# Will this change to a Trainium2 kernel pass its check?

The kernel runs 3 model parts in a row (w2v, aftf, olmo1) on the 8 cores of one Trainium2 chip. It is written with Tile and Bass and kept as a source tree under src/, which a build step joins into one file. The check builds it, runs it in the instruction-level simulator with the race detector on, and compares the outputs with a reference. The source before the change passes.

## The change

~~~diff
--- a/src/aftf/mlp.py
+++ /dev/null
@@ -1,28 +0,0 @@
-from src.aftf import config as c
-from src.common.kit import ACT, P
-from src.common.matmul import accumulate
-def swap_in(k):
-    h = k.sb("a_h2")
-    k.exchange.swap(h[:, 1].rearrange("p a j -> p (a j)"), h[:, 0].rearrange("p a j -> p (a j)"), h[:])
-def up(k, f, ring):
-    x, w, bias = k.sb("a_h2"), k.stream.get(f"a_up{f // 4}"), k.params["aftf"].col(k, "aftf_b_mup")
-    ps, at = ring.next()[:, 0, : 2 * c.OWN], f % 4 * P
-    accumulate(k, ps, [(w[:, a, at : at + P], x[:, :, a, :]) for a in range(8)])
-    hid = k.sb("a_hid")[:, f].rearrange("p s j -> p (s j)")
-    k.nc.scalar.activation(hid, ps, ACT.Gelu_apprx_tanh, bias=bias[:, f : f + 1])
-    if f % 4 == 3:
-        k.stream.free(f"a_up{f // 4}")
-def down(k, f, acc):
-    w, hid = k.stream.get(f"a_down{f // 4}"), k.sb("a_hid")[:, f].rearrange("p s j -> p (s j)")
-    for d in range(8):
-        acc.add(k, d, w[:, f % 4, d * P : d * P + P], hid, last=f == c.TILES - 1)
-    if f % 4 == 3:
-        k.stream.free(f"a_down{f // 4}")
-def swap_out(k, acc):
-    away, back = k.sb("a_away"), k.sb("a_back")
-    beside = acc.rows[:, :, :, c.OWN :]
-    k.nc.vector.tensor_copy(acc.like(away[:]), beside)
-    k.exchange.swap(back[:].rearrange("p a j -> p (a j)"), away[:].rearrange("p a j -> p (a j)"), back[:])
-def add_back(k, acc):
-    acc.add_columns(k, k.sb("a_back"))
-
--- a/src/aftf/outproj.py
+++ b/src/aftf/outproj.py
@@ -15,7 +15,7 @@
             acc.add(k, d, w[:, r % 4, d * 128 : d * 128 + 128], k.sb("a_mixed")[:, r, :], last=r == 7)
     k.stream.free("a_o0", "a_o1")
 def norm(k, acc, banks, idle):
-    t, out = k.params["aftf"], k.sb("a_h2")[:, 0]
+    t, out = k.params["aftf"], k.sb("a_mlp_h")[:, 0]
     gain, bias = t.col(k, "aftf_g_m"), t.col(k, "aftf_b_m")
     column_norm(k, "a_ln", acc.all, out, c.EPS, banks, like=acc.like, gain=gain, bias=bias, idle=idle)
     acc.add_bias(k, "aftf_b_mdown")
--- a/src/aftf/plan.py
+++ b/src/aftf/plan.py
@@ -1,4 +1,5 @@
 from src.aftf import config as c
+from src.common import mlp
 from src.common.arena import Region
 from src.common.kit import BF16, F32, P
 from src.common.norm import column_work
@@ -29,22 +30,16 @@
         r("a_mix", (P, 8, n), BF16, MIX, OUT),
         r("a_mix_own", (P, 8, n), BF16, c.OPENED, OUT),
         r("a_mixed", (P, 8, n), BF16, OUT, OUT),
-        r("a_h2", (P, 2, 8, n), BF16, OUT, 99),
-        r("a_hid", (P, c.TILES, 2, n), BF16, MLP, MLP),
-        r("a_away", (P, 8, n), BF16, MLP, HAND),
-        r("a_back", (P, 8, n), BF16, OUT, 99),
+        *mlp.regions("a_mlp", n, c.TILES, (OUT, HAND), (MLP, HAND)),
         r("y1T", (P, 8, n), BF16, HAND, 24),
         r("y1_rows", (P, c.WIDTH), BF16, HAND, 24),
     ]
 def loads(ins):
     cols = lambda name: ins[name].rearrange("(a p) f -> p a f", p=P)
-    four, eight = [P, 4, 1024], [P, 8, 512]
+    four = [P, 4, 1024]
     out = []
     for x in "kvqo":
         w = cols("aftf_w_" + x)
         out += [Load(f"a_{x}{i}", tuple(four), [(0, four, w[:, 4 * i : 4 * i + 4, :])]) for i in range(2)]
-    up, down = cols("aftf_w_mup"), cols("aftf_w_mdown")
-    out += [Load(f"a_up{i}", tuple(eight), [(0, eight, up[:, :, 512 * i : 512 * i + 512])]) for i in range(4)]
-    out += [Load(f"a_down{i}", tuple(four), [(0, four, down[:, 4 * i : 4 * i + 4, :])]) for i in range(4)]
-    return out
+    return out + mlp.loads("a", ins["aftf_w_mup"], ins["aftf_w_mdown"])
 
--- a/src/common/matmul.py
+++ b/src/common/matmul.py
@@ -7,7 +7,7 @@
         each, pitch = 8 // tile.shape[1], pitch or n
         self.n, self.each, self.begun = n, each, set()
         self.rows = tile[:, :, : each * pitch].rearrange("p b (e t) -> p b e t", e=each)
-        self.all = self.rows[:, :, :, :n]
+        self.all, self.beside = self.rows[:, :, :, :n], self.rows[:, :, :, n:]
     def like(self, ap):
         return ap.rearrange("p (b e) t -> p b e t", e=self.each)
     def add(self, k, i, stationary, moving, last=False):
--- a/src/common/mlp.py
+++ b/src/common/mlp.py
@@ -1,32 +1,55 @@
-from src.common.kit import ACT, P
+from src.common.arena import Region
+from src.common.kit import ACT, BF16, P
 from src.common.matmul import accumulate
 from src.common.stream import Load
 BLOCK = 512
-BLOCKS = 8
-def mlp_loads(tag, w_up, w_down):
+def loads(tag, w_up, w_down):
     up = w_up.rearrange("(a p) f -> p a f", p=P)
     down = w_down.rearrange("(a p) f -> p a f", p=P)
-    ups = [(f"{tag}_up{b}", [P, 8, BLOCK], up[:, :, b * BLOCK : b * BLOCK + BLOCK]) for b in range(BLOCKS)]
-    downs = [(f"{tag}_down{b}", [P, 4, 1024], down[:, 4 * b : 4 * b + 4, :]) for b in range(BLOCKS)]
-    return [Load(name, tuple(shape), [(0, shape, source)]) for name, shape, source in ups + downs]
-class Mlp:
-    def __init__(self, k, tag, x, hid, b_up, acc, ring, frees):
-        self.k, self.tag, self.x, self.hid, self.b_up, self.acc, self.ring = k, tag, x, hid, b_up, acc, ring
-        self.frees = frees
-    def up(self, f):
-        k, n, at, name = self.k, self.x.shape[2], f % 4 * P, f"{self.tag}_up{f // 4}"
-        w, ps = k.stream.get(name), self.ring.next()[:, 0, :n]
-        accumulate(k, ps, [(w[:, a, at : at + P], self.x[:, a, :]) for a in range(8)])
-        k.nc.scalar.activation(self.hid[:, f, :], ps, ACT.Gelu_apprx_tanh, bias=self.b_up[:, f : f + 1])
+    blocks = range(w_up.shape[1] // BLOCK)
+    out = [(f"{tag}_up{b}", [P, 8, BLOCK], up[:, :, b * BLOCK : b * BLOCK + BLOCK]) for b in blocks]
+    out += [(f"{tag}_down{b}", [P, 4, 1024], down[:, 4 * b : 4 * b + 4, :]) for b in blocks]
+    return [Load(name, tuple(shape), [(0, shape, source)]) for name, shape, source in out]
+def regions(name, n, tiles, opened, work):
+    return [
+        Region(name + "_h", (P, 2, 8, n), BF16, *opened),
+        Region(name + "_back", (P, 8, n), BF16, *opened),
+        Region(name + "_hid", (P, tiles, 2, n), BF16, *work),
+        Region(name + "_away", (P, 8, n), BF16, *work),
+    ]
+class PairMlp:
+    def __init__(self, k, name, tag, b_up, frees=True):
+        self.k, self.name, self.tag, self.b_up, self.frees = k, name, tag, b_up, frees
+        self.h, self.hid = k.sb(name + "_h"), k.sb(name + "_hid")
+        self.tiles, self.n = self.hid.shape[1], self.hid.shape[3]
+    def swap_in(self):
+        flat = lambda side: self.h[:, side].rearrange("p a j -> p (a j)")
+        self.k.exchange.swap(flat(1), flat(0), self.h[:])
+    def up(self, f, ring):
+        k, at, name = self.k, f % 4 * P, f"{self.tag}_up{f // 4}"
+        w, ps = k.stream.get(name), ring.next()[:, 0, : 2 * self.n]
+        accumulate(k, ps, [(w[:, a, at : at + P], self.h[:, :, a, :]) for a in range(8)])
+        out = self.hid[:, f].rearrange("p s j -> p (s j)")
+        k.nc.scalar.activation(out, ps, ACT.Gelu_apprx_tanh, bias=self.b_up[:, f : f + 1])
         if self.frees and f % 4 == 3:
             k.stream.free(name)
-    def down(self, f):
+    def down(self, f, acc, side=None):
         k, name = self.k, f"{self.tag}_down{f // 4}"
-        w = k.stream.get(name)
+        w, hid = k.stream.get(name), self.hid[:, f]
+        moving = hid.rearrange("p s j -> p (s j)") if side is None else hid[:, side, :]
         for d in range(8):
-            self.acc.add(k, d, w[:, f % 4, d * P : d * P + P], self.hid[:, f, :], last=f == 31)
-        if self.frees and f % 4 == 3:
+            acc.add(k, d, w[:, f % 4, d * P : d * P + P], moving, last=f == self.tiles - 1)
+        if self.frees and f % 4 == 3 and side != 1:
             k.stream.free(name)
-    def calls(self):
-        return [lambda f=f: self.up(f) for f in range(32)] + [lambda f=f: self.down(f) for f in range(32)]
+    def swap_out(self, partial, like):
+        away, back = self.k.sb(self.name + "_away"), self.k.sb(self.name + "_back")
+        self.k.nc.vector.tensor_copy(like(away[:]), partial)
+        flat = lambda tile: tile[:].rearrange("p a j -> p (a j)")
+        self.k.exchange.swap(flat(back), flat(away), back[:])
+    def add_back(self, acc):
+        acc.add_columns(self.k, self.k.sb(self.name + "_back"))
+    def ups(self, ring):
+        return [lambda f=f: self.up(f, ring) for f in range(self.tiles)]
+    def downs(self, acc, side=None):
+        return [lambda f=f: self.down(f, acc, side) for f in range(self.tiles)]
 
--- a/src/main.py
+++ b/src/main.py
@@ -11,8 +11,8 @@
 from src.olmo1 import plan as olmo1_plan
 from src.w2v import config as wc
 from src.w2v import plan as w2v_plan
-BEHIND = {"heads": "w_down1", "values": "a_o1", "mixed": "a_up1", "normed": "o_gate3"}
-SLOTS = [(0, 99)] * 17 + [(4, 11)] * 4
+BEHIND = {"heads": "a_k1", "mixed": "a_up1", "normed": "o_gate3"}
+SLOTS = [(0, 99)] * 17
 SBUF_BYTES = 207 * 1024
 def input_shard_spec():
     return wc.SPLIT | ac.SPLIT | oc.SPLIT
--- a/src/schedule.py
+++ b/src/schedule.py
@@ -1,18 +1,18 @@
 from src.aftf import enter as a_enter
 from src.aftf import handover as a_hand
 from src.aftf import mix as a_mix
-from src.aftf import mlp as a_mlp
 from src.aftf import near
 from src.aftf import outproj as a_out
-from src.aftf import config as ac
 from src.common import consts, exchange, params
 from src.common.arena import BankRing
-from src.common.mlp import Mlp
+from src.common.matmul import Columns
+from src.common.mlp import PairMlp
 from src.common.norm import ROOT_SET
 from src.common.order import Filler
 from src.common.warm import warm
 from src.olmo1 import down, enter as o_enter, fold, gateup, reduce
 from src.olmo1 import config as oc
+from src.w2v import config as c_w
 from src.w2v import handover, load, norm_in, outproj, pipeline
 GELU_SET, EXP_SET, SILU_SET = "gelu_apprx_tanh_and_others", "exp_and_others", "silu_and_others"
 def run(k):
@@ -20,10 +20,11 @@
     with exchange.opened(k, ["mix_own"], 2):
         first(k)
         attention(k, ring)
-    with exchange.opened(k, ["a_k_all", "a_v_all", "a_mix_own"], 4, [k.images[0][:, :]]):
+    received = ["w_a_h", "w_a_back", "w_b_h", "w_b_back", "a_k_all", "a_v_all", "a_mix_own"]
+    with exchange.opened(k, received, 8, [k.images[0][:, :]]):
         late = w2v(k, ring)
         acc = aftf_mix(k, ring, late)
-    with exchange.opened(k, ["a_h2", "a_back", "o_n_all", "o_recv"], 14, [image[:, :] for image in k.images]):
+    with exchange.opened(k, ["a_mlp_h", "a_mlp_back", "o_n_all", "o_recv"], 14, [image[:, :] for image in k.images]):
         olmo1(k, ring, aftf_mlp(k, ring, acc, late))
 def first(k):
     nc = k.nc
@@ -49,64 +50,75 @@
     norm_in.turn_own(k, ring((0, 1)))
     for i, name in enumerate(("w2v", "aftf", "olmo1")):
         k.params[name].turn(k, 2 + i)
-    accs = {"a": outproj.begin(k, "a", k.arena.bank(5)), "b": outproj.begin(k, "b", k.arena.bank(6, 2))}
+    accs = {"a": outproj.begin(k, "a", k.arena.bank(4, 2), pitch=128), "b": outproj.begin(k, "b", k.arena.bank(6, 2))}
     for part in "ab":
         outproj.project(k, part, accs[part], 0)
     warm(k, 2, 6)
     outproj.project(k, "a", accs["a"], 1)
     between = Filler([lambda: outproj.project(k, "b", accs["b"], 1), lambda: warm(k, 2, 5), lambda: warm(k, 2, 6)])
-    outproj.norm(k, "a", accs["a"], ring((3, 4)), on_act=True, idle=lambda: between.take(1))
+    outproj.norm(k, "a", accs["a"], ring((3, 1)), on_act=True, idle=lambda: between.take(1))
     k.stream.free("w_o0", "w_o1")
     k.nc.scalar.preload_act_table_set(GELU_SET)
     b_up = k.params["w2v"].col(k, "w2v_b_up")
-    part_a = Filler(Mlp(k, "w", k.sb("h2T_a"), k.sb("hidT_a"), b_up, accs["a"], ring((0, 1, 2)), frees=False).calls())
-    outproj.norm(k, "b", accs["b"], ring((3, 4)), on_act=False, idle=lambda: part_a.take(8))
-    k.stream.add_late()
-    part_a.take(4)
-    near.turn(k, ring((3, 4)))
+    parts = {part: PairMlp(k, f"w_{part}", "w", b_up, frees=part == "b") for part in "ab"}
+    parts["a"].swap_in()
+    accs["a"].add_bias(k, "w2v_b_down")
+    near.turn(k, ring((0, 2)))
+    part_a = Filler(parts["a"].ups(ring((0, 1, 2))))
+    outproj.norm(k, "b", accs["b"], ring((3,)), on_act=False, idle=lambda: part_a.take(5))
+    k.nc.scalar.copy(accs["b"].like(k.sb("r1_b")[:]), accs["b"].all)
+    parts["b"].swap_in()
+    part_a.add(parts["a"].downs(accs["a"]))
     part_a.take()
+    parts["a"].swap_out(accs["a"].beside, accs["a"].like)
+    acc_b = [Columns(k.arena.bank(6, 2), c_w.PARTS["b"][0]) for _ in range(2)]
+    ups, downs = Filler(parts["b"].ups(ring((2, 3)))), Filler(parts["b"].downs(acc_b[1], 1))
+    ups.take(5)
+    parts["a"].add_back(accs["a"])
     handover.columns(k, accs["a"], k.sb("a_in")[:])
-    part_b = Mlp(k, "w", k.sb("h2T_b"), k.sb("hidT_b"), b_up, accs["b"], ring((3, 4)), frees=True).calls()
+    def turn_back():
+        parts["b"].swap_out(acc_b[1].all, acc_b[1].like)
+        acc_b[0].add_bias(k, "w2v_b_down")
     def finish():
-        handover.columns(k, accs["b"], k.sb("y0T_b")[:])
+        parts["b"].add_back(acc_b[0])
+        handover.columns(k, acc_b[0], k.sb("y0T_b")[:], k.sb("r1_b")[:])
         handover.rows(k, "b", k.sb("y0T_b"), ring((3,)))
-    return Filler(part_b[:32]), Filler(part_b[32:]), finish
+    downs.add([turn_back, *parts["b"].downs(acc_b[0], 0), finish])
+    return ups, downs
 def aftf_mix(k, ring, late):
-    ups, downs, _ = late
-    rows = Filler([lambda: handover.rows(k, "a", k.sb("a_in"), ring((2,))), lambda: handover.send(k, "a"), lambda: None])
-    a_enter.norm(k, ring((0, 1)), idle=lambda: (ups.take(4), rows.take(1)))
+    ups, downs = late
+    rows = Filler([lambda: handover.rows(k, "a", k.sb("a_in"), ring((4,))), lambda: handover.send(k, "a"), lambda: None])
+    a_enter.norm(k, ring((0, 1)), idle=lambda: (ups.take(3), rows.take(1)))
     a_enter.send(k, "k", k.arena.bank(0))
-    a_enter.send(k, "v", k.arena.bank(1), "values")
-    ups.take(10)
+    a_enter.send(k, "v", k.arena.bank(1))
+    ups.take()
     k.nc.scalar.preload_act_table_set(EXP_SET)
     acc = a_out.begin(k, k.arena.bank(0, 2))
     a_mix.heavy(k)
     downs.take(6)
-    a_mix.turn(k, ring((5, 2)))
-    downs.take(2)
-    a_mix.weigh(k, ring((5, 2)))
+    a_mix.turn(k, ring((4, 5)))
+    downs.take(3)
+    a_mix.weigh(k, ring((4, 5)))
     Filler(a_enter.query_calls(k, k.arena.bank(2))).take()
     k.nc.scalar.preload_act_table_set(GELU_SET)
-    downs.take(6)
+    downs.take(8)
     return acc
 def aftf_mlp(k, ring, acc, late):
-    ups, downs, finish = late
+    _, downs = late
     a_out.project(k, acc)
-    a_out.norm(k, acc, ring((2, 5)), idle=lambda: ups.take(4))
-    a_mlp.swap_in(k)
-    ups.take()
+    a_out.norm(k, acc, ring((2, 5)), idle=lambda: downs.take(2))
+    pair = PairMlp(k, "a_mlp", "a", k.params["aftf"].col(k, "aftf_b_mup"))
+    pair.swap_in()
     downs.take(9)
-    mlp_ring = ring((2, 5, 3))
-    for f in range(ac.TILES):
-        a_mlp.up(k, f, mlp_ring)
+    for call in pair.ups(ring((2, 5, 4))):
+        call()
     folds = Filler(fold.calls(k, "o_gate0", "o_up0", "o_gate1", "o_up1"))
-    for f in range(ac.TILES):
-        a_mlp.down(k, f, acc)
+    for call in pair.downs(acc):
+        call()
         folds.take(1)
-    a_mlp.swap_out(k, acc)
+    pair.swap_out(acc.beside, acc.like)
     downs.take()
-    finish()
-    a_mlp.add_back(k, acc)
+    pair.add_back(acc)
     a_hand.columns(k, acc)
     return folds
 def olmo1(k, ring, folds):
--- a/src/w2v/config.py
+++ b/src/w2v/config.py
@@ -12,8 +12,11 @@
     "b": (96, ((0, 0, 40, 0), (1, 0, 40, 40), (1, 64, 80, 80)), 64),
 }
 OWN = 160
+HIDDEN = INNER // 2
+INNER_TILES = HIDDEN // 128
 SPLIT = {name: (None, ("core_b", "hbm")) for name in ("w2v_w_q", "w2v_w_k", "w2v_w_v")}
 SPLIT |= {name: (("core_b", "hbm"),) for name in ("w2v_b_q", "w2v_b_k", "w2v_b_v")}
+SPLIT |= {"w2v_w_up": (None, "hbm"), "w2v_b_up": ("hbm",), "w2v_w_down": ("hbm", None)}
 FIRST_VECTORS = [("w2v_g_a", WIDTH), ("w2v_b_a", WIDTH), ("w2v_b_q", 256), ("w2v_b_k", 256)]
-VECTORS = [("w2v_g_m", WIDTH), ("w2v_b_m", WIDTH), ("w2v_b_up", INNER)]
+VECTORS = [("w2v_g_m", WIDTH), ("w2v_b_m", WIDTH), ("w2v_b_up", HIDDEN)]
 
--- a/src/w2v/handover.py
+++ b/src/w2v/handover.py
@@ -1,7 +1,10 @@
-from src.common.kit import BF16, P
+from src.common.kit import ALU, BF16, P
 from src.w2v import config as c
-def columns(k, acc, out):
-    k.nc.vector.tensor_copy(acc.like(out), acc.all)
+def columns(k, acc, out, residual=None):
+    if residual is None:
+        k.nc.vector.tensor_copy(acc.like(out), acc.all)
+    else:
+        k.nc.vector.tensor_tensor(acc.like(out), acc.all, acc.like(residual), op=ALU.add)
 def rows(k, part, y, ring):
     n, ps = c.PARTS[part][0], ring.next(BF16)
     for a in range(8):
--- a/src/w2v/outproj.py
+++ b/src/w2v/outproj.py
@@ -1,8 +1,8 @@
 from src.common.matmul import Columns
 from src.common.norm import column_norm
 from src.w2v import config as c
-def begin(k, part, tile):
-    acc = Columns(tile, c.PARTS[part][0])
+def begin(k, part, tile, pitch=None):
+    acc = Columns(tile, c.PARTS[part][0], pitch)
     acc.add_bias(k, "w2v_b_o")
     acc.add_columns(k, k.sb(f"xT_{part}"))
     return acc
@@ -19,8 +19,7 @@
 def norm(k, part, acc, banks, on_act, idle=None):
     t = k.params["w2v"]
     column_norm(
-        k, f"w_ln_{part}", acc.all, k.sb(f"h2T_{part}")[:], c.EPS, banks, like=acc.like,
+        k, f"w_ln_{part}", acc.all, k.sb(f"w_{part}_h")[:, 0], c.EPS, banks, like=acc.like,
         gain=t.col(k, "w2v_g_m"), bias=t.col(k, "w2v_b_m"), on_act=on_act, idle=idle,
     )
-    acc.add_bias(k, "w2v_b_down")
 
--- a/src/w2v/plan.py
+++ b/src/w2v/plan.py
@@ -1,6 +1,6 @@
+from src.common import mlp
 from src.common.arena import Region
 from src.common.kit import BF16, F32, P
-from src.common.mlp import mlp_loads
 from src.common.norm import column_work
 from src.common.stream import Load
 from src.w2v import config as c
@@ -15,8 +15,7 @@
             r(f"xT_{part}", (P, 8, n), BF16, OUT, OUT),
             r(f"mix_{part}", (P, c.PAIRS, 4, n), BF16, OUT, OUT),
             *column_work(f"w_ln_{part}", n, (OUT, OUT)),
-            r(f"h2T_{part}", (P, 8, n), BF16, OUT, LAST[part]),
-            r(f"hidT_{part}", (P, 32, n), BF16, MLP, LAST[part]),
+            *mlp.regions(f"w_{part}", n, c.INNER_TILES, (OUT, LAST[part]), (MLP, LAST[part])),
             r(f"y0_rows_{part}", (P, c.WIDTH), BF16, ROWS[part], 20),
         ]
     return parts + [
@@ -35,6 +34,7 @@
         *(r(f"mix_rows{i}", (P, c.TILES, P), BF16, ATTN, ATTN) for i in range(2)),
         r("mixT", (P, c.PAIRS, c.HALF), BF16, ATTN, OUT),
         r("mix_own", (P, c.PAIRS, 8, c.OWN_HALF), BF16, LOAD, OUT),
+        r("r1_b", (P, 8, c.PARTS["b"][0]), F32, OUT, LATE),
         r("y0T_b", (P, 8, c.PARTS["b"][0]), BF16, LATE, LATE),
     ]
 def loads(ins):
@@ -44,5 +44,5 @@
     v = Load("w_v", tuple(half), [(0, half, cols("w2v_w_v"))])
     out = cols("w2v_w_o")
     o = [Load(f"w_o{i}", (P, 4, 1024), [(0, [P, 4, 1024], out[:, 4 * i : 4 * i + 4, :])]) for i in range(2)]
-    return [qk, v, *o, *mlp_loads("w", ins["w2v_w_up"], ins["w2v_w_down"])]
+    return [qk, v, *o, *mlp.loads("w", ins["w2v_w_up"], ins["w2v_w_down"])]
 
~~~

## Review

The diff replaces h2T_a, h2T_b, hidT_a and hidT_b with regions from mlp.regions whose lifetimes come from OUT, MLP and LAST, and adds r1_b from OUT to LATE. Starting from that hunk of src/w2v/plan.py: which phase numbers do OUT, MLP, LATE, LAST and ROWS hold, and which tiles share those phases?

~~~text
$ cat -n src/w2v/plan.py | sed -n '1,50p'
1	from src.common.arena import Region
2	from src.common.kit import BF16, F32, P
3	from src.common.mlp import mlp_loads
4	from src.common.norm import column_work
5	from src.common.stream import Load
6	from src.w2v import config as c
7	LOAD, NORM, ATTN, OUT, MLP, HAND = range(6)
8	LATE = 15
9	LAST, ROWS = {"a": MLP, "b": LATE}, {"a": 10, "b": LATE}
10	def regions():
11	    r = Region
12	    parts = []
13	    for part, (n, _, _) in c.PARTS.items():
14	        parts += [
15	            r(f"xT_{part}", (P, 8, n), BF16, OUT, OUT),
16	            r(f"mix_{part}", (P, c.PAIRS, 4, n), BF16, OUT, OUT),
17	            *column_work(f"w_ln_{part}", n, (OUT, OUT)),
18	            r(f"h2T_{part}", (P, 8, n), BF16, OUT, LAST[part]),
19	            r(f"hidT_{part}", (P, 32, n), BF16, MLP, LAST[part]),
20	            r(f"y0_rows_{part}", (P, c.WIDTH), BF16, ROWS[part], 20),
21	        ]
22	    return parts + [
23	        r("x_seg", (P, c.TILES, c.WIDTH), BF16, LOAD, NORM),
24	        r("x_own", (P, 2, c.WIDTH), BF16, LOAD, OUT),
25	        r("row_stats", (P, c.TILES, 4, 6), F32, NORM, NORM),
26	        r("hT", (P, 8, c.HALF), BF16, NORM, ATTN),
27	        r("b_v_wide", (P, 256), BF16, LOAD, ATTN),
28	        r("qT", (P, c.PAIRS, c.HALF), BF16, NORM, ATTN),
29	        r("kT", (P, c.PAIRS, c.HALF), BF16, NORM, ATTN),
30	        r("values", (P, c.TILES, c.HEADS, c.HEAD), BF16, ATTN, ATTN),
31	        r("neg_max", (P, c.HEADS * c.TILES), F32, ATTN, ATTN),
32	        r("sums", (P, c.HEADS * c.TILES), F32, ATTN, ATTN),
33	        *(r(f"weights{i}", (P, c.HALF), BF16, ATTN, ATTN) for i in range(4)),
34	        *(r(f"pT{i}", (P, c.TILES, c.HALF), BF16, ATTN, ATTN) for i in range(2)),
35	        *(r(f"mix_rows{i}", (P, c.TILES, P), BF16, ATTN, ATTN) for i in range(2)),
36	        r("mixT", (P, c.PAIRS, c.HALF), BF16, ATTN, OUT),
37	        r("mix_own", (P, c.PAIRS, 8, c.OWN_HALF), BF16, LOAD, OUT),
38	        r("y0T_b", (P, 8, c.PARTS["b"][0]), BF16, LATE, LATE),
39	    ]
40	def loads(ins):
41	    cols = lambda name: ins[name].rearrange("(a p) f -> p a f", p=P)
42	    half = [P, 8, 256]
43	    qk = Load("w_qk", (P, 2, 8 * 256), [(0, half, cols("w2v_w_q")), (2048, half, cols("w2v_w_k"))])
44	    v = Load("w_v", tuple(half), [(0, half, cols("w2v_w_v"))])
45	    out = cols("w2v_w_o")
46	    o = [Load(f"w_o{i}", (P, 4, 1024), [(0, [P, 4, 1024], out[:, 4 * i : 4 * i + 4, :])]) for i in range(2)]
47	    return [qk, v, *o, *mlp_loads("w", ins["w2v_w_up"], ins["w2v_w_down"])]
~~~

OUT is 3, MLP 4, LATE 15; line 17 gives w_ln work OUT to OUT, while LAST is MLP for part a and LATE for part b. The changed schedule still interleaves norm b with part a's ups. The diff imports Region from src/common/arena.py: how does that file place regions by phase, and what orders two regions on the same bytes?

~~~text
$ cat -n src/common/arena.py | sed -n '1,75p'
1	import random
2	from dataclasses import dataclass
3	from src.common.kit import F32, P
4	BANK = 2048
5	BANKS = 8
6	_GRAIN = 64
7	@dataclass(frozen=True)
8	class Region:
9	    name: str
10	    shape: tuple
11	    dtype: object
12	    first: int
13	    last: int
14	    @property
15	    def bytes(self):
16	        size = 2 if self.dtype.name == "bfloat16" else 4
17	        for n in self.shape[1:]:
18	            size *= n
19	        return -(-size // _GRAIN) * _GRAIN
20	def _first_fit(order):
21	    placed, at = [], {}
22	    for r in order:
23	        start = 0
24	        for low, high, first, last in placed:
25	            if first <= r.last and r.first <= last:
26	                if start + r.bytes <= low:
27	                    break
28	                start = max(start, high)
29	        at[r.name] = start
30	        placed.append((start, start + r.bytes, r.first, r.last))
31	        placed.sort()
32	    return at, max(high for _, high, _, _ in placed)
33	def plan_offsets(regions, limit):
34	    dice, best = random.Random(1), None
35	    for attempt in range(400):
36	        spread = attempt and 1.5
37	        order = sorted(regions, key=lambda r: (r.last - r.first < 90, -r.bytes * (1 + spread * dice.random()), r.first))
38	        at, top = _first_fit(order)
39	        if top <= limit:
40	            return at
41	        best = min(best or top, top)
42	    live = {s: sum(r.bytes for r in regions if r.first <= s <= r.last) for s in range(100)}
43	    full = sorted(live, key=live.get)[-1]
44	    raise AssertionError(f"arena: the best plan takes {best} of {limit} bytes; stage {full} alone holds {live[full]}")
45	class Arena:
46	    def __init__(self, tc, stack, regions, limit):
47	        names = [r.name for r in regions]
48	        assert len(set(names)) == len(names), "arena: a name is taken twice"
49	        self.regions = {r.name: r for r in regions}
50	        self.offsets = plan_offsets(regions, limit)
51	        self.sbuf = stack.enter_context(tc.sbuf_pool(name="arena", bufs=1))
52	        self.psum = stack.enter_context(tc.psum_pool(name="banks", bufs=1))
53	        self.tiles = {}
54	    @property
55	    def top(self):
56	        return max(self.offsets[r.name] + r.bytes for r in self.regions.values())
57	    def tile(self, name):
58	        if name not in self.tiles:
59	            r = self.regions[name]
60	            self.tiles[name] = self.sbuf.tile(list(r.shape), r.dtype, offset=self.offsets[name], tag=name, name=name)
61	        return self.tiles[name]
62	    def fresh(self, name, tag):
63	        r = self.regions[name]
64	        return self.sbuf.tile(list(r.shape), r.dtype, offset=self.offsets[name], tag=tag, name=tag)
65	    def bank(self, first, count=1, dtype=F32):
66	        per = BANK // (2 if dtype.name == "bfloat16" else 4)
67	        tag = f"bank{first}x{count}_{dtype.name}"
68	        return self.psum.tile([P, count, per], dtype, offset=first * BANK, tag=tag, name=tag)
69	class BankRing:
70	    def __init__(self, arena, starts, count=1, dtype=F32):
71	        self.arena, self.starts, self.count, self.dtype, self.turn = arena, starts, count, dtype, 0
72	    def next(self, dtype=None):
73	        first = self.starts[self.turn % len(self.starts)]
74	        self.turn += 1
75	        return self.arena.bank(first, self.count, dtype or self.dtype)
~~~

Regions may share bytes when phases do not meet; sb caches a tile at first call, bank makes a new tile per call. Open: the two bank(6, 2) tiles made together in schedule.py but used second first; w_a_hid made before norm b runs; ring((3,)) of one bank; swap counts. Following column_norm from the diff: how many banks does it hold at once, and which tiles are made when?

~~~text
$ cat -n src/common/norm.py | sed -n '1,70p'
1	from src.common.consts import EPSILON
2	from src.common.arena import Region
3	from src.common.kit import ACT, ALU, BF16, F32, I32, P
4	from src.common.matmul import accumulate
5	ROOT_SET = "natural_log_exp_and_others"
6	ROOT_MAGIC, ROOT_STEP, ROOT_SCALE = 0x5F1FFFF9, 2.38924456, -0.703952253
7	def inverse_root(k, out, var, eps):
8	    k.nc.scalar.activation(out, var, ACT.Ln, bias=k.sb(EPSILON[eps])[:])
9	    k.nc.scalar.activation(out, out, ACT.Exp, scale=-0.5)
10	def inverse_root_dve(k, y, var, eps, work):
11	    (v, t), nc = work, k.nc
12	    nc.vector.tensor_scalar(v, var, eps, None, op0=ALU.add)
13	    guess = y.bitcast(I32)
14	    nc.vector.tensor_scalar(guess, v.bitcast(I32), 1, -1, op0=ALU.logical_shift_right, op1=ALU.bitwise_xor)
15	    nc.vector.tensor_scalar_add_int(guess, guess, ROOT_MAGIC + 1)
16	    for factor, summand in ((None, -ROOT_STEP), (-0.5 * ROOT_SCALE**2, 1.5)):
17	        nc.vector.tensor_tensor(t, y, y, op=ALU.mult)
18	        if factor is None:
19	            nc.vector.tensor_tensor(t, t, v, op=ALU.mult)
20	        else:
21	            nc.vector.scalar_tensor_tensor(t, v, factor, t, op0=ALU.mult, op1=ALU.mult)
22	        nc.vector.scalar_tensor_tensor(y, t, summand, y, op0=ALU.add, op1=ALU.mult)
23	def row_stats(k, x, stats):
24	    rows = x.shape[0]
25	    for half in range(2):
26	        k.nc.vector.bn_stats(stats[:rows, half, :], x[:, half * 512 : half * 512 + 512])
27	    k.nc.vector.bn_aggr(stats[:rows, 2, 0:2], stats[:rows, 0:2, :])
28	def row_norm(k, x, eps, stats, on_act):
29	    nc, rows = k.nc, x.shape[0]
30	    mean, var, scale, shift = stats[:rows, 2, 0:1], stats[:rows, 2, 1:2], stats[:rows, 3, 0:1], stats[:rows, 3, 1:2]
31	    inverse_root(k, scale, var, eps)
32	    nc.vector.scalar_tensor_tensor(shift, mean, -1.0, scale, op0=ALU.mult, op1=ALU.mult)
33	    if on_act:
34	        nc.scalar.activation(x, x, ACT.Identity, bias=shift, scale=scale)
35	    else:
36	        nc.vector.tensor_scalar(x, x, scale, shift, op0=ALU.mult, op1=ALU.add)
37	def column_work(tag, n, life):
38	    return [
39	        Region(tag + "_b", (P, 8, n), BF16, *life),
40	        Region(tag + "_cen", (P, 8, n), F32, *life),
41	        Region(tag + "_gained", (P, 8, n), F32, *life),
42	        Region(tag + "_sq", (P, 8, n), BF16, *life),
43	        Region(tag + "_rstd", (P, 3, n), F32, *life),
44	    ]
45	def column_norm(k, tag, x, out, eps, banks, copy=None, like=lambda ap: ap, gain=None, bias=None, on_act=False, idle=None):
46	    nc, n, idle = k.nc, out.shape[2], idle or (lambda: None)
47	    cen, gained, sq, roots = (k.sb(f"{tag}_{part}")[:] for part in ("cen", "gained", "sq", "rstd"))
48	    rstd, full = roots[:, 0, :], [P, 8, n]
49	    ones, shape = k.sb("mean_of_1024"), list(x.shape)
50	    wide = lambda ap: (ap.unsqueeze(1) if len(shape) == 3 else ap.unsqueeze(1).unsqueeze(1)).to_broadcast(shape)
51	    in_psum = copy is None
52	    if in_psum:
53	        copy = k.sb(tag + "_b")[:]
54	        nc.scalar.copy(like(copy), x)
55	    idle()
56	    mean = banks.next()[:, 0, :n]
57	    accumulate(k, mean, [(ones[:], copy[:, i, :]) for i in range(8)])
58	    idle()
59	    if in_psum:
60	        nc.vector.tensor_copy(rstd, mean)
61	        mean = rstd
62	    nc.vector.tensor_tensor(like(cen), x, wide(mean), op=ALU.subtract)
63	    nc.scalar.activation(sq, cen, ACT.Square)
64	    if gain is not None:
65	        nc.vector.tensor_tensor(gained, cen, gain.unsqueeze(2).to_broadcast(full), op=ALU.mult)
66	        cen = gained
67	    var = banks.next()[:, 0, :n]
68	    accumulate(k, var, [(ones[:], sq[:, i, :]) for i in range(8)])
69	    idle()
70	    if on_act:
~~~

Starting from k.exchange.swap and exchange.opened in the diff: src/common/exchange.py is imported in src/schedule.py, so which of its lines define the swap, the opening, the semaphores and the counts of the exchange?

~~~text
$ grep -rnE 'def |semaphore|sem\b|wait_ge|\.swap\(|opened\(' src/common/exchange.py
8:def opened(k, regions, exchanges, others=()):
14:    def __init__(self, k, cc):
16:    def gather(self, dst, src, pattern, name=None):
18:    def scatter(self, dst, src, pattern, name=None):
20:    def _broadcast(self, dst, src, name, **how):
21:        sem = self.sems.pop(0)
22:        inc = self.cc.remote_dma_broadcast_einops(dst, src, remote_sem=sem, **how)
23:        self.cc.wait_inc(sem, inc, acquire=[dst, *self.k.stream.waiting(name)])
25:    def to_rank0(self, moves, whole):
26:        sem = self.sems.pop(0)
33:                    slots[rank], src, remote_sem=sem, pid=target.pnc, routing_id=target.rid, dma_engine_mask=engines[rank]
36:                self.cc.wait_inc(sem, len(moves) * sum(mask.bit_count() for mask in engines), acquire=[whole])
37:    def store(self, i, *part):
40:    def swap(self, dst, src, whole):
41:        sem, count = self.sems.pop(0), 0
47:            self.cc.remote_dma(dst, src, remote_sem=sem, pid=target.pnc, routing_id=target.rid, dma_engine_mask=engines)
48:        self.cc.wait_inc(sem, count, acquire=[whole])
50:    def _chip_of(arm):
~~~

The banks answer: column_norm copies mean out before it takes var, so ring((3,)) holds one bank at a time there. Its work tiles are first made by sb inside norm b, after PairMlp has made w_a_hid and w_b_hid. The exchange lines show one semaphore per swap. Following sbuf_pool from arena.py: where does Tile decide what a tile placed over another's offset waits for?

~~~text
$ grep -rnE 'overlap|released|release\(|def tile\(|offset.*tag|slot' lib/concourse/tile.py
(library or docs, not printed)
~~~

Those lines did not show the wait of a placed tile; line 55 of lib/concourse/tile.py points to a module of slot turns. The open hazards are w_a_hid over the w_ln_b work, two tiles of bank 6 used in reverse order of making, and swap counts. Following sbuf_pool and offset in arena.py: which pages say what a tile over another's bytes does, and what a later use of the older tile does?

~~~text
$ grep -rnE '(offset=|overlapping|same (bytes|slot|tag)|older tile|earlier tile|bufs=1).{0,200}' docs
(library or docs, not printed)
~~~

The grep pointed to docs/trainium-docs/programming-models/02-tile.md lines 48 to 65: tiles with offsets may overlap, Tile adds waits based on earlier written tiles, and one instruction reading one tile and writing another on its bytes deadlocks. Does the order come from making the tile or from its first write, and what happens to later use of the older tile, as for acc_b[0]?

~~~text
$ cat -n docs/trainium-docs/programming-models/02-tile.md | sed -n '44,67p'
(library or docs, not printed)
~~~

Line 48 answers: a tile's first write, not its making, waits for the last use of tiles written earlier on its bytes. So reverse making of acc_b alone does no harm, but w_ln_b work placed under w_a_hid could: ups come in norm b's idle, before later w_ln_b writes. From regions in src/aftf/plan.py and src/w2v/plan.py: which other regions, phases and sizes decide first-fit placement?

~~~text
$ grep -rnE '\br\(f?"|Region\(|[^_]regions\(\)|column_work\(|range\([0-9]+\)$|(HALF|PAIRS|TILES|OWN|OPENED|HEADS|HEAD|WIDTH|TOKENS|ROWS)\b.* = ' src
src/olmo1/config.py:1:TOKENS, WIDTH, INNER = 256, 2048, 8192
src/olmo1/config.py:2:OWN = 32
src/olmo1/config.py:4:OPENED = 13
src/olmo1/config.py:6:TILES = INNER // 8 // 128
src/olmo1/plan.py:6:ENTER, GATHER, GATE, DOWN, REDUCE, OUT = range(18, 24)
src/olmo1/plan.py:7:def regions():
src/olmo1/plan.py:10:        *column_work("o_ln", n, (ENTER, ENTER)),
src/olmo1/plan.py:11:        r("o_n", (P, 8, n), BF16, ENTER, GATHER),
src/olmo1/plan.py:12:        r("o_n_all", (P, 8, 8, n), BF16, c.OPENED, GATE),
src/olmo1/plan.py:13:        *(r(f"o_scaled{i}", (P, 256), F32, 14, GATE) for i in range(4)),
src/olmo1/plan.py:14:        *(r(f"o_silu{i}", (P, c.TOKENS), F32, GATE, GATE) for i in range(2)),
src/olmo1/plan.py:15:        r("o_hid", (P, c.TILES, c.TOKENS), BF16, GATE, DOWN),
src/olmo1/plan.py:16:        *(r(f"o_part{i}", (P, c.WIDTH // 2), BF16, DOWN, REDUCE) for i in range(4)),
src/olmo1/plan.py:17:        r("o_recv", (P, 4, 8, P), BF16, c.OPENED, REDUCE),
src/olmo1/plan.py:18:        r("o_res", (P, 4, P), BF16, ENTER, REDUCE),
src/olmo1/plan.py:19:        r("y2", (P, 4, P), BF16, REDUCE, OUT),
src/main.py:23:    regions = [*consts.regions(), *params.row_regions(), *Stream.regions(SLOTS), *w2v_plan.regions(), *aftf_plan.regions(), *olmo1_plan.regions()]
src/main.py:25:        regions += table.regions()
src/common/params.py:4:ROWS = {"w2v_b_o": 0, "w2v_b_down": 32, "aftf_b_o": 64, "aftf_b_mdown": 96}
src/common/params.py:6:    return [Region("bias_rows", (P, 1024), BF16, 0, 99)]
src/common/params.py:21:            Region(self.name + "_rows", (P, P), BF16, 0, 3),
src/common/params.py:22:            Region(self.name + "_cols", (P, self.rows), F32, *self.life),
src/common/norm.py:37:def column_work(tag, n, life):
src/common/norm.py:39:        Region(tag + "_b", (P, 8, n), BF16, *life),
src/common/norm.py:40:        Region(tag + "_cen", (P, 8, n), F32, *life),
src/common/norm.py:41:        Region(tag + "_gained", (P, 8, n), F32, *life),
src/common/norm.py:42:        Region(tag + "_sq", (P, 8, n), BF16, *life),
src/common/norm.py:43:        Region(tag + "_rstd", (P, 3, n), F32, *life),
src/common/stream.py:21:        return [Region(f"slot{i}", (P, SLOT), BF16, *life) for i, life in enumerate(lives)]
src/common/consts.py:5:def regions():
src/common/consts.py:7:        Region("identity", (P, P), BF16, *ALWAYS),
src/common/consts.py:8:        Region("ones", (P, 512), BF16, *ALWAYS),
src/common/consts.py:9:        Region("mean_of_1024", (P, P), BF16, *ALWAYS),
src/common/consts.py:10:        Region("by_owner", (P, P), BF16, *ALWAYS),
src/common/consts.py:11:        Region("identity_f32", (P, P), F32, 0, 0),
src/common/consts.py:12:        *(Region(name, (P, 1), F32, *ALWAYS) for name in EPSILON.values()),
src/aftf/config.py:1:TOKENS, WIDTH, INNER = 512, 1024, 4096
src/aftf/config.py:2:OWN = 64
src/aftf/config.py:4:TILES = HIDDEN // 128
src/aftf/config.py:6:OPENED = 3
(100 lines in all)
~~~

The regions show that Stream slots are placed by the same first fit, so dropping the four slots of (4, 11) in SLOTS frees bytes in phase 4, where w_a_hid could now land under w_ln_b. The Region lines of src/aftf were cut short. Following src/aftf/config.py and plan.py of the diff: which aftf regions live in phases 3 and 4, with which sizes?

~~~text
$ grep -rnE '^ +\*?\(?r\(f?"|column_work\("|^[A-Z][A-Za-z, _]* = ' src/aftf
src/aftf/config.py:1:TOKENS, WIDTH, INNER = 512, 1024, 4096
src/aftf/config.py:2:OWN = 64
src/aftf/config.py:3:HIDDEN = INNER // 2
src/aftf/config.py:4:TILES = HIDDEN // 128
src/aftf/config.py:5:EPS = 1e-05
src/aftf/config.py:6:OPENED = 3
src/aftf/config.py:7:ALL = ("core_a", "core_b", "hbm")
src/aftf/config.py:8:SPLIT = {"aftf_b_k": (ALL,), "aftf_b_v": (ALL,), "aftf_b_mup": ("hbm",), "aftf_w_mup": (None, "hbm"), "aftf_w_mdown": ("hbm", None)}
src/aftf/config.py:9:VECTORS = [
src/aftf/plan.py:6:LOAD, NEAR = 0, 4
src/aftf/plan.py:7:ENTER, PROJECT, MIX, OUT, MLP, HAND = range(10, 16)
src/aftf/plan.py:11:        r("pos", (P, 4, 512), BF16, LOAD, NEAR),
src/aftf/plan.py:12:        r("mask", (P, 4, 512), BF16, LOAD, NEAR),
src/aftf/plan.py:13:        r("pos_max", (P, 4), F32, LOAD, NEAR),
src/aftf/plan.py:14:        r("nearT", (P, 4, 512), BF16, NEAR, MIX),
src/aftf/plan.py:15:        r("a_in", (P, 8, n), BF16, 4, 20),
src/aftf/plan.py:16:        *column_work("a_ln", n, (ENTER, MLP)),
src/aftf/plan.py:17:        r("a_h", (P, 8, n), BF16, ENTER, OUT),
src/aftf/plan.py:18:        r("a_k", (P, 8, n), F32, PROJECT, MIX),
src/aftf/plan.py:19:        r("a_v", (P, 8, n), BF16, PROJECT, MIX),
src/aftf/plan.py:20:        r("a_q", (P, 8, n), F32, PROJECT, OUT),
src/aftf/plan.py:21:        r("a_half_b_q", (P, 8), F32, PROJECT, OUT),
src/aftf/plan.py:22:        r("a_k_all", (P, 8, n), F32, c.OPENED, MIX),
src/aftf/plan.py:23:        r("a_v_all", (P, 8, n), BF16, c.OPENED, MIX),
src/aftf/plan.py:24:        r("a_top", (P, 3), F32, MIX, MIX),
src/aftf/plan.py:25:        r("a_heavyT", (P, 512), BF16, MIX, MIX),
src/aftf/plan.py:26:        r("a_hvT", (P, 512), BF16, MIX, MIX),
src/aftf/plan.py:27:        r("a_heavy_rows", (P, 4, 256), BF16, MIX, MIX),
src/aftf/plan.py:28:        r("a_inv", (P, 512), F32, MIX, MIX),
src/aftf/plan.py:29:        r("a_mix", (P, 8, n), BF16, MIX, OUT),
src/aftf/plan.py:30:        r("a_mix_own", (P, 8, n), BF16, c.OPENED, OUT),
src/aftf/plan.py:31:        r("a_mixed", (P, 8, n), BF16, OUT, OUT),
src/aftf/plan.py:32:        r("a_h2", (P, 2, 8, n), BF16, OUT, 99),
src/aftf/plan.py:33:        r("a_hid", (P, c.TILES, 2, n), BF16, MLP, MLP),
src/aftf/plan.py:34:        r("a_away", (P, 8, n), BF16, MLP, HAND),
src/aftf/plan.py:35:        r("a_back", (P, 8, n), BF16, OUT, 99),
src/aftf/plan.py:36:        r("y1T", (P, 8, n), BF16, HAND, 24),
src/aftf/plan.py:37:        r("y1_rows", (P, c.WIDTH), BF16, HAND, 24),
~~~

Region sizes of part a and part b and of the ATTN tiles depend on constants of src/w2v/config.py, which the diff changes. Which values do HALF, PAIRS, TILES, HEADS, HEAD, OWN_HALF and PARTS hold there?

~~~text
$ grep -rnE '^[A-Z][A-Za-z_, ]* = |^ +"[ab]":' src/w2v/config.py
1:TOKENS, WIDTH, INNER = 1280, 1024, 4096
2:HALF = 640
3:TILES = 5
4:HEAD = 64
5:HEADS, PAIRS = 4, 2
6:CHUNKS = ((0, 3), (3, 2))
7:OWN_HALF = 80
8:EPS = 1e-05
9:SCALE = 0.125
10:PARTS = {
11:    "a": (64, ((0, 40, 80, 0), (1, 40, 64, 40)), 0),
12:    "b": (96, ((0, 0, 40, 0), (1, 0, 40, 40), (1, 64, 80, 80)), 64),
14:OWN = 160
15:SPLIT = {name: (None, ("core_b", "hbm")) for name in ("w2v_w_q", "w2v_w_k", "w2v_w_v")}
17:FIRST_VECTORS = [("w2v_g_a", WIDTH), ("w2v_b_a", WIDTH), ("w2v_b_q", 256), ("w2v_b_k", 256)]
18:VECTORS = [("w2v_g_m", WIDTH), ("w2v_b_m", WIDTH), ("w2v_b_up", INNER)]
~~~

The constants give w_a_hid 16*2*64*2 = 4096 bytes in phase 4, nearT 4*512*2 = 4096 in 4 to 12, w_ln_b_cen and w_ln_b_gained 8*96*4 = 3072 each in phase 3; first-fit order likely puts them on shared bytes just above the permanent regions. From SLOTS and SBUF_BYTES in src/main.py: which limit does the plan get, and does Tile keep the traced order?

~~~text
$ cat -n src/main.py | sed -n '14,62p'
14	BEHIND = {"heads": "w_down1", "values": "a_o1", "mixed": "a_up1", "normed": "o_gate3"}
15	SLOTS = [(0, 99)] * 17 + [(4, 11)] * 4
16	SBUF_BYTES = 207 * 1024
17	def input_shard_spec():
18	    return wc.SPLIT | ac.SPLIT | oc.SPLIT
19	def tile_stack_w2v_aftf_olmo1_kernel(tc, ins, outs):
20	    k = Kit(tc, ins, outs)
21	    vectors = {"w2v_first": wc.FIRST_VECTORS, "w2v": wc.VECTORS, "aftf": ac.VECTORS, "olmo1": oc.VECTORS}
22	    k.params = {name: Table(name, listed, (0, 99)) for name, listed in vectors.items()}
23	    regions = [*consts.regions(), *params.row_regions(), *Stream.regions(SLOTS), *w2v_plan.regions(), *aftf_plan.regions(), *olmo1_plan.regions()]
24	    for table in k.params.values():
25	        regions += table.regions()
26	    with ExitStack() as stack:
27	        k.arena = Arena(tc, stack, regions, SBUF_BYTES)
28	        loads = [*w2v_plan.loads(ins), *aftf_plan.loads(ins), *olmo1_plan.loads(ins)]
29	        k.stream = Stream(k, mark(loads, **BEHIND), SLOTS)
30	        k.images = [k.nc.dram_tensor(f"y{i}_image", list(out.shape), BF16) for i, out in enumerate(outs)]
31	        with tc.manual_schedule():
32	            schedule.run(k)
~~~

nearT matters because the diff moves near.turn ahead of norm b, so its write now precedes w_ln_b_cen. Which lines of src/ write and read nearT and SLOT, and what lives do the constant and parameter regions have?

~~~text
$ grep -rnE 'nearT|^SLOT|^ALWAYS|manual_schedule|Filler:|self\.life =|def take|def turn\(|Table\(' src
src/main.py:15:SLOTS = [(0, 99)] * 17 + [(4, 11)] * 4
src/main.py:22:    k.params = {name: Table(name, listed, (0, 99)) for name, listed in vectors.items()}
src/main.py:31:        with tc.manual_schedule():
src/common/params.py:29:    def turn(self, k, bank):
src/common/stream.py:4:SLOT = 4096
src/common/order.py:15:class Filler:
src/common/order.py:20:    def take(self, count=None):
src/common/consts.py:3:ALWAYS = (0, 99)
src/aftf/mix.py:14:def turn(k, ring):
src/aftf/mix.py:24:    nc, rows, near = k.nc, k.sb("a_heavy_rows"), k.sb("nearT")
src/aftf/near.py:20:def turn(k, ring):
src/aftf/near.py:28:        nc.vector.tensor_copy(k.sb("nearT")[:, i, :], ps)
src/aftf/plan.py:14:        r("nearT", (P, 4, 512), BF16, NEAR, MIX),
src/w2v/norm_in.py:8:def turn(k, i, banks):
src/w2v/attn.py:16:def turn(k, weights, i, pT, ring):
src/w2v/pipeline.py:29:    def turn(head, i, weights, pT):
~~~

SBUF_BYTES is 211968, the 17 slots take 139264 of it, and src/main.py line 31 runs the schedule under manual_schedule, which likely keeps traced order. src/aftf/near.py line 28 writes nearT on nc.vector, and src/aftf/mix.py line 24 takes it later. Those lines printed no lives of tables other than (0, 99). Does the check stop on a cycle of waits around norm b?

## Verdict

1. The change drops the four (4, 11) slots of 8192 bytes and moves near.turn ahead of norm b. Norm b still runs part a's ups in its idle.
2. Before, first fit (arena.py 20-44) put those slots lowest in phase 4, so w_ln_b work (phase 3) likely shared bytes with them, and add_late came after norm b.
3. Now, above the permanent regions, the first order gives o_recv 0-8192, w_b_hid 8192-14336, w_a_hid 0-4096 and nearT 4096-8192. In phase 3, w_ln_b_cen takes 0-3072 and w_ln_b_gained 3072-6144. That order likely fits 211968 bytes less 139264 of slots and the small constants; its whole top was not worked out to the last small region.
4. A tile's first write waits for the last use of tiles written earlier on its bytes (02-tile.md 48). The idle at norm.py 55 writes w_a_hid before w_ln_b_cen is written at 62. The last readers of w_a_hid are part a's downs, traced after norm b, behind its var matmul at 68, which needs cen through sq. That is a cycle. nearT (near.py 28, taken up in mix.py 24) closes another through gained.
5. Closed: acc_b made in reverse, since first writes count; ring((3,)), since norm.py 60 copies mean out before line 67.
6. Open: swap counts, stream order, matmul start flags. The cycle weighs most.

Forecast: deadlock.

## The check

~~~text
tile_stack_w2v_aftf_olmo1.py: 37 modules, 1266 lines
E   concourse.bass_interp.DeadlockException: Deadlock detected!
E   Tile w_ln_b_cen_1607 (needed by I-1723, InstTensorTensor from src/common/norm.py:62) is waiting for a slot of tag 'w_ln_b_cen' (without tag= or offset=, a tile's tag is its name) of pool 'arena' (bufs=1); live tiles on the bytes of that tag's free slots: w_a_hid_1298.
E   If tiles on the same bytes must be live at the same time, give one of them other bytes, for example with offset= or a larger ring window.
Core 0 deadlocked waiting for tile slot w_ln_b_cen_1607 (space=SB, bytes=393216, tag=Some("w_ln_b_cen_arena_95")) in I-1723
(cores stuck: [0]; every core's waits and its program are in check.log)
1 failed
~~~

## Finding the cause

The build named w_ln_b_cen, needed at src/common/norm.py line 62, waiting on live w_a_hid, as worked out. A life of the w_ln_b work that reaches phase 4 would keep the two on separate bytes. Before that life is set, which lines of src/ still use other phase 3 tiles (xT, mix, mixT, mix_own, x_own) that later first writes could meet?

~~~text
$ grep -rnE 'sb\(f?"(xT_|mix_|mixT|mix_own|x_own|w_ln|pos|mask)|column_work\(|w_ln_' src
src/olmo1/plan.py:10:        *column_work("o_ln", n, (ENTER, ENTER)),
src/common/norm.py:37:def column_work(tag, n, life):
src/aftf/near.py:5:        queue.dma_start(out=k.sb("pos")[:, i, :], in_=rows[2 * i : 2 * i + 2])
src/aftf/near.py:7:    nc, m = k.nc, k.sb("mask")
src/aftf/near.py:15:    nc, pos, top = k.nc, k.sb("pos"), k.sb("pos_max")
src/aftf/near.py:19:        nc.gpsimd.tensor_tensor(pos[:, i, :], pos[:, i, :], k.sb("mask")[:, i, :], op=ALU.mult)
src/aftf/near.py:26:                columns = k.sb("pos")[:, t, 2 * i + odd :: 8]
src/aftf/plan.py:17:        *column_work("a_ln", n, (ENTER, MLP)),
src/w2v/norm_in.py:30:            nc.tensor.transpose(ps[:, a, :], k.sb("x_own")[:n, s, a * P : a * P + P], k.sb("identity")[:n, :n])
src/w2v/norm_in.py:34:                    nc.vector.tensor_copy(k.sb(f"xT_{part}")[:, :, at : at + high - low], ps[:, :, low:high])
src/w2v/attn.py:35:    mixT = k.sb("mixT")[:, pair, :]
src/w2v/attn.py:44:    k.exchange.scatter(k.sb("mix_own")[:, pair], mixT.rearrange("p (c t) -> p c t", c=8), "R p S t -> S p R t", "heads" if pair else None)
src/w2v/plan.py:17:            *column_work(f"w_ln_{part}", n, (OUT, OUT)),
src/w2v/outproj.py:7:    acc.add_columns(k, k.sb(f"xT_{part}"))
src/w2v/outproj.py:10:    mix = k.sb(f"mix_{part}")[:, pair]
src/w2v/outproj.py:12:        source = k.sb("mix_own")[:, pair, 4 * s : 4 * s + 4, low:high]
src/w2v/outproj.py:22:        k, f"w_ln_{part}", acc.all, k.sb(f"w_{part}_h")[:, 0], c.EPS, banks, like=acc.like,
src/w2v/load.py:15:            queue.dma_start(out=k.sb("x_own")[40 * o : 40 * o + 40, s, :], in_=rows[s, o, :, bass.ds(k.rank_on(queue), 1), :])
~~~

near.turn now comes before norm b and writes nearT, which lives from phase 4 to 12. Following src/aftf/near.py line 28 from the earlier grep: which other tiles does near.turn touch, and does a phase 3 life of any of them end too early?

~~~text
$ cat -n src/aftf/near.py | sed -n '1,30p'
1	from src.common.kit import ACT, ALU, AX, BF16, P
2	def load(k, queue):
3	    rows = k.ins["aftf_pos"].rearrange("(j c) r -> c j r", c=8)
4	    for i in range(4):
5	        queue.dma_start(out=k.sb("pos")[:, i, :], in_=rows[2 * i : 2 * i + 2])
6	def mask(k):
7	    nc, m = k.nc, k.sb("mask")
8	    nc.gpsimd.memset(m[:], 1.0)
9	    for c in range(8):
10	        part = m[c % 2 * 64 : c % 2 * 64 + 64, c // 2, :]
11	        nc.gpsimd.affine_select(
12	            out=part, in_=part, compare_op=ALU.is_ge, fill=0.0, base=c, pattern=[[-1, 512]], channel_multiplier=8
13	        )
14	def weights(k):
15	    nc, pos, top = k.nc, k.sb("pos"), k.sb("pos_max")
16	    nc.vector.tensor_reduce(top[:], pos[:], axis=AX.X, op=ALU.max, negate=True)
17	    for i in range(4):
18	        nc.scalar.activation(pos[:, i, :], pos[:, i, :], ACT.Exp, bias=top[:, i : i + 1])
19	        nc.gpsimd.tensor_tensor(pos[:, i, :], pos[:, i, :], k.sb("mask")[:, i, :], op=ALU.mult)
20	def turn(k, ring):
21	    nc = k.nc
22	    for i in range(4):
23	        ps = ring.next(BF16)[:, 0, :512]
24	        for odd in range(2):
25	            for t in range(4):
26	                columns = k.sb("pos")[:, t, 2 * i + odd :: 8]
27	                nc.tensor.transpose(ps[64 * odd : 64 * odd + 64, t * P : t * P + P], columns, k.sb("identity")[:])
28	        nc.vector.tensor_copy(k.sb("nearT")[:, i, :], ps)
~~~

src/ now holds the changed schedule. Which calls of src/schedule.py stand between the first write of a phase 4 tile and the last use of a phase 3 tile, in traced order?

~~~text
$ cat -n src/schedule.py | sed -n '29,92p'
29	def first(k):
30	    nc = k.nc
31	    k.params["w2v_first"].load(k, nc.scalar)
32	    nc.scalar.preload_act_table_set(ROOT_SET)
33	    load.load_half(k)
34	    k.stream.start()
35	    consts.build(k)
36	    near.mask(k)
37	    load.load_bias(k, nc.gpsimd)
38	    near.load(k, nc.gpsimd)
39	    load.load_own(k, nc.gpsimd)
40	    for name in ("w2v", "aftf", "olmo1"):
41	        k.params[name].load(k, nc.gpsimd)
42	    params.load_rows(k, nc.gpsimd)
43	    k.params["w2v_first"].turn(k, 7)
44	def attention(k, ring):
45	    warm(k, 6, 12)
46	    pipeline.enter(k, (ring((0, 1, 2, 3)), ring((5, 7, 0, 1))), ring((4, 2, 3)), 6)
47	    pipeline.attend(k, ring((6, 7)), ring((0, 2), 2), ring((4, 5)), ring((6,)), 7)
48	def w2v(k, ring):
49	    near.weights(k)
50	    norm_in.turn_own(k, ring((0, 1)))
51	    for i, name in enumerate(("w2v", "aftf", "olmo1")):
52	        k.params[name].turn(k, 2 + i)
53	    accs = {"a": outproj.begin(k, "a", k.arena.bank(4, 2), pitch=128), "b": outproj.begin(k, "b", k.arena.bank(6, 2))}
54	    for part in "ab":
55	        outproj.project(k, part, accs[part], 0)
56	    warm(k, 2, 6)
57	    outproj.project(k, "a", accs["a"], 1)
58	    between = Filler([lambda: outproj.project(k, "b", accs["b"], 1), lambda: warm(k, 2, 5), lambda: warm(k, 2, 6)])
59	    outproj.norm(k, "a", accs["a"], ring((3, 1)), on_act=True, idle=lambda: between.take(1))
60	    k.stream.free("w_o0", "w_o1")
61	    k.nc.scalar.preload_act_table_set(GELU_SET)
62	    b_up = k.params["w2v"].col(k, "w2v_b_up")
63	    parts = {part: PairMlp(k, f"w_{part}", "w", b_up, frees=part == "b") for part in "ab"}
64	    parts["a"].swap_in()
65	    accs["a"].add_bias(k, "w2v_b_down")
66	    near.turn(k, ring((0, 2)))
67	    part_a = Filler(parts["a"].ups(ring((0, 1, 2))))
68	    outproj.norm(k, "b", accs["b"], ring((3,)), on_act=False, idle=lambda: part_a.take(5))
69	    k.nc.scalar.copy(accs["b"].like(k.sb("r1_b")[:]), accs["b"].all)
70	    parts["b"].swap_in()
71	    part_a.add(parts["a"].downs(accs["a"]))
72	    part_a.take()
73	    parts["a"].swap_out(accs["a"].beside, accs["a"].like)
74	    acc_b = [Columns(k.arena.bank(6, 2), c_w.PARTS["b"][0]) for _ in range(2)]
75	    ups, downs = Filler(parts["b"].ups(ring((2, 3)))), Filler(parts["b"].downs(acc_b[1], 1))
76	    ups.take(5)
77	    parts["a"].add_back(accs["a"])
78	    handover.columns(k, accs["a"], k.sb("a_in")[:])
79	    def turn_back():
80	        parts["b"].swap_out(acc_b[1].all, acc_b[1].like)
81	        acc_b[0].add_bias(k, "w2v_b_down")
82	    def finish():
83	        parts["b"].add_back(acc_b[0])
84	        handover.columns(k, acc_b[0], k.sb("y0T_b")[:], k.sb("r1_b")[:])
85	        handover.rows(k, "b", k.sb("y0T_b"), ring((3,)))
86	    downs.add([turn_back, *parts["b"].downs(acc_b[0], 0), finish])
87	    return ups, downs
88	def aftf_mix(k, ring, late):
89	    ups, downs = late
90	    rows = Filler([lambda: handover.rows(k, "a", k.sb("a_in"), ring((4,))), lambda: handover.send(k, "a"), lambda: None])
91	    a_enter.norm(k, ring((0, 1)), idle=lambda: (ups.take(3), rows.take(1)))
92	    a_enter.send(k, "k", k.arena.bank(0))
~~~

Those lines answer both questions: besides its PSUM banks near.turn touches pos, identity and nearT, with no tile whose life ends in phase 3, and schedule.py lines 66 to 68 put near.turn and ups of part a ahead of the end of norm b. xT and mix_ are used before line 63 or in the idle of norm a. Does a life of the w_ln work through MLP let the build and the run pass?

The message names w_ln_b_cen, needed by the subtract at src/common/norm.py line 62, waiting for w_a_hid on the same bytes. src/w2v/plan.py line 17 gives the w_ln work the life OUT to OUT, while w_a_hid lives in MLP, so first fit may let them share bytes. In src/schedule.py line 68 the idle of norm b runs ups of part a, which write w_a_hid before w_ln_b_cen. The downs that read w_a_hid last are traced at line 72, after norm b, so each waits for the other. near.turn at line 66, now ahead of norm b, likely does the like with nearT. The change in SLOTS likely set it off: the (4, 11) slots used to fill the low bytes of phase 4.

~~~diff
--- a/src/w2v/plan.py
+++ b/src/w2v/plan.py
@@ -14,7 +14,7 @@
         parts += [
             r(f"xT_{part}", (P, 8, n), BF16, OUT, OUT),
             r(f"mix_{part}", (P, c.PAIRS, 4, n), BF16, OUT, OUT),
-            *column_work(f"w_ln_{part}", n, (OUT, OUT)),
+            *column_work(f"w_ln_{part}", n, (OUT, MLP)),
             *mlp.regions(f"w_{part}", n, c.INNER_TILES, (OUT, LAST[part]), (MLP, LAST[part])),
             r(f"y0_rows_{part}", (P, c.WIDTH), BF16, ROWS[part], 20),
         ]
~~~

The arena likely still finds a plan within its limit, and the w_ln_b work no longer shares bytes with w_a_hid or nearT. The build likely gets past norm.py line 62 and the check likely passes; swap counts and matmul starts remain unread.

~~~text
tile_stack_w2v_aftf_olmo1.py: 37 modules, 1266 lines
Relative error of output 0 in the simulator: 3.336e-03
Relative error of output 1 in the simulator: 4.501e-03
Relative error of output 2 in the simulator: 5.542e-03
1 passed
~~~

## Why

In src/w2v/plan.py the w_ln_b work lived in OUT and w_a_hid in MLP, so the first fit in src/common/arena.py could give them shared bytes. The idle of norm b in src/schedule.py ran ups of part a, which write w_a_hid, ahead of src/common/norm.py line 62, which writes w_ln_b_cen, while part a's downs, which read w_a_hid, were traced after norm b. The build deadlocked with w_ln_b_cen waiting on live w_a_hid. Extending the w_ln life to MLP, the patch's sole edit, made the check pass. The runs do not isolate the removal of the (4, 11) slots as the trigger, nor a second cycle through nearT. In these runs, disjoint phases for norm b's work and part a's hidden tile passed before the change and failed after it, and phases that meet in MLP passed.

Read before the verdict: src/w2v/plan.py:1-50, src/common/arena.py:1-75, src/common/norm.py:1-70, docs/trainium-docs/programming-models/02-tile.md:44-67, src/main.py:14-62.
